# Will this change to a Trainium2 kernel pass its check?

The kernel runs 3 model parts in a row (whispd, granmoe, helium) on the 8 cores of one Trainium2 chip. It is written with Tile and Bass and kept as a source tree under src/, which a build step joins into one file. The check builds it, runs it in the instruction-level simulator with the race detector on, and compares the outputs with a reference. The source before the change passes.

## The change

~~~diff
--- a/src/pace.py
+++ b/src/pace.py
@@ -1,8 +1,9 @@
 STEPS = (
-    ("wcq.0", 5, ()),
-    ("wd0.3", 5, (("cross.mix_t", 1),)),
-    ("wg2.0", 5, (("mlp.part", 2),)),
-    ("wg2.2", 8, (("hand.act", 1), ("hand.dve", 1))),
+    ("wco.0", 5, ()),
+    ("wup.0", 5, (("kv.vals", 6),)),
+    ("wd0.0", 5, (("cross.mix_t", 1),)),
+    ("wd1.3", 5, (("mlp.part", 2),)),
+    ("wg2.0", 5, (("hand.act", 1), ("hand.dve", 1))),
 )
 def set(loads):
     steps, ahead = {name: (n, after) for name, n, after in STEPS}, loads[0].ahead
~~~

## Review

The change rewrites the table STEPS in src/pace.py: the entries wcq.0, wd0.3 and wg2.2 go, and wco.0, wup.0, wd0.0 and wd1.3 come in, with wg2.0 altered. What does set in src/pace.py do with the number and the pairs of each entry?

~~~text
$ cat -n src/pace.py | sed -n '1,60p'
1	STEPS = (
2	    ("wcq.0", 5, ()),
3	    ("wd0.3", 5, (("cross.mix_t", 1),)),
4	    ("wg2.0", 5, (("mlp.part", 2),)),
5	    ("wg2.2", 8, (("hand.act", 1), ("hand.dve", 1))),
6	)
7	def set(loads):
8	    steps, ahead = {name: (n, after) for name, n, after in STEPS}, loads[0].ahead
9	    for load in loads:
10	        ahead, after = steps.pop(load.name, (ahead, ()))
11	        load.ahead, load.after = ahead, (*after, *load.after)
12	    assert not steps, steps
~~~

The function set in src/pace.py walks loads in order, carries ahead forward from the last named entry, prepends the pairs to load.after, and asserts that each name exists. Where in src/ are ahead, after and pace set and used?

~~~text
$ grep -rnE 'ahead|\.after|pace|after=' src
src/pace.py:8:    steps, ahead = {name: (n, after) for name, n, after in STEPS}, loads[0].ahead
src/pace.py:10:        ahead, after = steps.pop(load.name, (ahead, ()))
src/pace.py:11:        load.ahead, load.after = ahead, (*after, *load.after)
src/schedule.py:1:from src import pace
src/schedule.py:15:    pace.set(every)
src/common/arena.py:2:from types import SimpleNamespace
src/common/arena.py:21:    t = SimpleNamespace()
src/common/stream.py:3:    def __init__(self, name, dst, src, after=(), ahead=RING):
src/common/stream.py:4:        self.name, self.dst, self.src, self.after, self.ahead = name, dst, src, after, ahead
src/common/stream.py:11:        for name, count in load.after:
src/common/stream.py:13:        for before in sorted({i - load.ahead, i - RING}):
src/common/context.py:1:from types import SimpleNamespace
src/common/context.py:17:        self.at = SimpleNamespace(
~~~

The grep showed that src/schedule.py line 15 calls pace.set and that src/common/stream.py lines 11 to 13 use after and ahead together with RING. How does src/common/stream.py turn the pairs and the number into waits?

~~~text
$ cat -n src/common/stream.py | sed -n '1,60p'
1	RING = 8
2	class Load:
3	    def __init__(self, name, dst, src, after=(), ahead=RING):
4	        self.name, self.dst, self.src, self.after, self.ahead = name, dst, src, after, ahead
5	def slot(k, i):
6	    return k.sem(f"stream.{i % RING}")
7	def complete(k, engine, i):
8	    engine.wait_ge(slot(k, i), 16 * (i // RING + 1))
9	def issue(k, loads, first=0, end=None):
10	    for i, load in list(enumerate(loads))[first:end]:
11	        for name, count in load.after:
12	            k.sp.wait_ge(k.sem(name), count)
13	        for before in sorted({i - load.ahead, i - RING}):
14	            if before >= 0:
15	                complete(k, k.sp, before)
16	        k.sp.dma_start(out=load.dst, in_=load.src).then_inc(slot(k, i), 16)
17	def need(k, engine, index, name):
18	    complete(k, engine, index[name])
~~~

Load i waits on the sync engine for its pairs, then for loads i minus ahead and i minus 8, and issues one DMA. In what order does src/schedule.py, whose line 15 calls pace.set, list the loads?

~~~text
$ cat -n src/schedule.py | sed -n '1,60p'
1	from src import pace
2	from src.common import consts, exchange, stream, tables, vectors, warm
3	from src.common.order import wait
4	from src.granmoe import combine, experts, fold
5	from src.granmoe import loads as granmoe_loads
6	from src.granmoe import tokens as granmoe_tokens
7	from src.helium import attend, cache, output
8	from src.helium import loads as helium_loads
9	from src.helium import qkv as helium_qkv
10	from src.helium import tokens as helium_tokens
11	from src.whispd import biases, cross_attn, cross_kv, cross_q, handover, loads, mlp, norms, out_proj, qkv, self_attn
12	NORM = 28
13	def emit(k):
14	    every = loads.weights(k) + granmoe_loads.weights(k) + helium_loads.caches(k) + helium_loads.weights(k)
15	    pace.set(every)
16	    index = {load.name: i for i, load in enumerate(every)}
17	    enter(k, every)
18	    whispd(k, index)
19	    granmoe(k, index)
20	    helium(k, index)
21	    settle(k)
22	def enter(k, every):
23	    stream.issue(k, every, 0, 1)
24	    vectors.fetch(k, k.sp, "gain", loads.group(k, "gain"))
25	    stream.issue(k, every, 1)
26	    tables.logs(k)
27	    k.locate()
28	    vectors.fetch(k, k.pool, "keys", loads.group(k, "keys"))
29	    consts.emit(k)
30	    consts.below_keys(k, 0, 3)
31	    vectors.fetch(k, k.pool, "values", loads.group(k, "values"))
32	    vectors.fetch(k, k.pool, "out", loads.below_x(k))
33	    exchange.meet(k)
34	    for name in ("cross", "mlp"):
35	        vectors.fetch(k, k.pool, name, loads.group(k, name))
36	    vectors.fetch(k, k.pool, "granmoe", granmoe_loads.vectors(k))
37	    vectors.fetch(k, k.pool, "helium", helium_loads.vectors(k))
38	def whispd(k, index):
39	    self_attention(k, index)
40	    cross_attention(k, index)
41	    feed_forward(k, index)
42	def self_attention(k, index):
43	    t = k.t
44	    wait(k, k.pe, ("consts.pool", 1), ("consts.dve", 2))
45	    warm.spin(k, 30, bank=3)
46	    norms.statistics(k, index)
47	    norms.normalize(k)
48	    cross_kv.turned(k, 0, index)
49	    cross_kv.lifted(k, 0)
50	    norms.first_gains(k)
51	    qkv.seed(k)
52	    biases.keys(k)
53	    norms.turn_in(k)
54	    cross_kv.product_keys(k, 0, index)
55	    cross_kv.keys_copied(k, 0)
56	    consts.below_keys(k, 3, 8)
57	    cross_kv.product_values(k, 0, index)
58	    cross_kv.values_copied(k, 0)
59	    qkv.queries(k, index)
60	    qkv.keys(k, index)
~~~

The list order is loads.weights, then granmoe, then helium. What does the rest of emit in src/schedule.py order?

~~~text
$ cat -n src/schedule.py | sed -n '60,139p'
60	    qkv.keys(k, index)
61	    cross_kv.turned(k, 1, index)
62	    cross_kv.lifted(k, 1)
63	    self_attn.scores(k)
64	    self_attn.maxima(k)
65	    consts.below_keys(k, 8, 12)
66	    qkv.values(k, index)
67	    self_attn.rows(k)
68	    biases.values(k)
69	    self_attn.shift(k)
70	    self_attn.mix(k)
71	    cross_kv.product_keys(k, 1, index)
72	    self_attn.turned(k)
73	    cross_kv.keys_copied(k, 1)
74	    out_proj.gather(k, "heads", t.mix_t, t.mix_all, ("self.dve", 7))
75	    source_tiles(k, index)
76	    out_proj.project(k, "heads", index, "wo", t.mix_all)
77	def source_tiles(k, index):
78	    for i in range(1, 6):
79	        if i < 5:
80	            cross_kv.turned(k, i + 1, index)
81	            cross_kv.lifted(k, i + 1)
82	        if i > 1:
83	            cross_kv.product_keys(k, i, index)
84	            cross_kv.keys_copied(k, i)
85	        cross_kv.product_values(k, i, index)
86	        cross_kv.values_copied(k, i)
87	        if i == 2:
88	            out_proj.seed_x(k, index)
89	        if i % 2:
90	            cross_kv.piece(k, i // 2)
91	        if i == 3:
92	            cross_q.seed(k)
93	            norms.other_gains(k)
94	def cross_attention(k, index):
95	    t = k.t
96	    wait(k, k.pe, ("kv.keys", 12))
97	    warm.spin(k, 24, bank=6)
98	    norms.before_cross(k)
99	    cross_q.emit(k, index)
100	    warm.spin(k, 8, bank=6)
101	    cross_attn.emit(k, lambda: out_proj.seed_bias(k))
102	    cross_attn.finish(k)
103	    out_proj.gather(k, "heads2", t.mix_t2, t.mix_all2, ("cross.mix_t", 1))
104	    warm.spin(k, 24, bank=3)
105	    mlp.seed(k)
106	    granmoe_tokens.gain(k)
107	    consts.emit_folds(k)
108	    cache.rotation(k)
109	    out_proj.project(k, "heads2", index, "wco", t.mix_all2)
110	def feed_forward(k, index):
111	    warm.spin(k, NORM, bank=3)
112	    norms.before_mlp(k)
113	    tables.gelu(k)
114	    mlp.up(k, index)
115	    mlp.quarter(k)
116	    tables.logs(k)
117	    mlp.down(k, index)
118	    handover.scatter(k)
119	    fold.expert(k, 0, index)
120	    handover.emit(k)
121	    fold.expert(k, 1, index)
122	def granmoe(k, index):
123	    cache.zeros(k)
124	    exchange.blank_elsewhere(k, k.t.y0, k.t.y0_rest, k.t.y1, k.t.y2)
125	    granmoe_tokens.spread(k)
126	    granmoe_tokens.factor(k)
127	    tables.silu(k)
128	    handover.rows(k)
129	    experts.emit(k, index)
130	    combine.part(k)
131	def helium(k, index):
132	    tables.logs(k)
133	    combine.scatter_helium(k)
134	    cache.keys(k, 0, index)
135	    cache.keys(k, 1, index)
136	    combine.gather_helium(k)
137	    cache.keys(k, 2, index)
138	    warm.spin(k, 16, bank=4)
139	    helium_tokens.emit(k)
~~~

The order of emission is now known: source_tiles, cross attention with wco, feed_forward with up and down, then granmoe and helium. What exact order and piece counts does src/whispd/loads.py give?

~~~text
$ cat -n src/whispd/loads.py | sed -n '1,60p'
1	from src.common.stream import Load
2	from src.common.vectors import as_row, by_partition
3	from src.whispd import config as c
4	GAINS = {"g_a": c.GAIN_A, "b_a": c.BIAS_A, "g_c": c.GAIN_C, "b_c": c.BIAS_C, "g_m": c.GAIN_M, "b_m": c.BIAS_M}
5	ROWS = {"b_q": c.B_Q, "b_k": c.B_K, "b_v": c.B_V, "b_ck": c.B_CK, "b_cv": c.B_CV, "b_cq": c.B_CQ, "b_co": c.B_CO, "b_up": c.B_UP, "b_down": c.B_DOWN}
6	def vector(k, name):
7	    src = k.ins["whispd_" + name]
8	    if name in GAINS:
9	        return k.t.gains_in[:, GAINS[name] : GAINS[name] + 6], by_partition(src[:], 6)
10	    return k.t.rows[0:1, ROWS[name] : ROWS[name] + src.shape[0]], as_row(src[:])
11	GROUPS = {
12	    "gain": ("g_a", "b_a"),
13	    "keys": ("b_q", "b_ck", "b_k"),
14	    "values": ("b_cv", "b_v"),
15	    "cross": ("g_c", "b_c", "b_cq"),
16	    "mlp": ("b_co", "g_m", "b_m", "b_up", "b_down"),
17	}
18	def group(k, name):
19	    return [vector(k, v) for v in GROUPS[name]]
20	def below_x(k):
21	    return [(k.t.x[96:97, i, :], as_row(k.ins["whispd_b_o"][:])) for i in range(2)]
22	def _rows(k, dst, name, pieces=1):
23	    w, src, n = getattr(k.t, dst), k.ins["whispd_" + name].rearrange("(p c) n -> p c n", c=6), 6 // pieces
24	    return [Load(f"{dst}.{i}", w[:, n * i : n * i + n, :], src[:, n * i : n * i + n, :]) for i in range(pieces)]
25	def weights(k):
26	    mem = k.ins["whispd_mem"].rearrange("(p i) d -> p i d", p=128)
27	    mem = [Load(f"mem.{a}", k.t.mem[:, a:b, :], mem[:, a:b, :]) for a, b in ((0, 1), (1, 3), (3, 6))]
28	    down = k.ins["whispd_w_down"].rearrange("(m p) n -> p m n", p=128)
29	    down = [Load(f"wdown.{m}", k.t.wdown[:, m, :], down[:, m, :]) for m in range(6)]
30	    return [
31	        Load("x", k.t.x[0:96], k.ins["whispd_x"].rearrange("(p r) d -> r p d", p=2)),
32	        mem[0],
33	        *_rows(k, "wck", "w_ck"),
34	        *_rows(k, "wcv", "w_cv"),
35	        *_rows(k, "wq", "w_q"),
36	        *_rows(k, "wk", "w_k"),
37	        mem[1],
38	        *_rows(k, "wv", "w_v"),
39	        mem[2],
40	        *_rows(k, "wo", "w_o", 6),
41	        *_rows(k, "wcq", "w_cq"),
42	        *_rows(k, "wco", "w_co", 6),
43	        *_rows(k, "wup", "w_up", 6),
44	        *down,
45	    ]
~~~

The list gives x at 0, mem.0 at 1, wck.0 to wk.0 at 2 to 5, mem.1 at 6, wv.0 at 7, mem.3 at 8, wo at 9 to 14, wcq.0 at 15, wco at 16 to 21, wup at 22 to 27 and wdown at 28 to 33. What order, names and destinations does src/granmoe/loads.py give?

~~~text
$ cat -n src/granmoe/loads.py | sed -n '1,40p'
1	from src.common.stream import Load
2	from src.granmoe.config import BLOCKS, EXPERTS
3	def vectors(k):
4	    gain = k.ins["granmoe_g_m"]
5	    rows = [(k.t.moe_gain_in[:, s : s + n], gain[f : f + 128 * n].rearrange("(p c) -> p c", c=n)) for s, f, n in BLOCKS]
6	    return rows + [(k.t.gates[:], k.ins["granmoe_gates"][:, :])]
7	def block(slot):
8	    return slot // 2 * 2
9	def weights(k):
10	    out = []
11	    for e in range(EXPERTS):
12	        for short, name in (("wg", "gate"), ("wu", "up")):
13	            src, dst = k.ins["granmoe_w_" + name], getattr(k.t, f"{short}{e}")
14	            for s, f, n in BLOCKS:
15	                rows = src[e, f : f + 128 * n, :].rearrange("(p c) n -> p c n", c=n)
16	                out += [Load(f"{short}{e}.{s + c}", dst[:, s + c : s + c + 2, :], rows[:, c : c + 2, :]) for c in range(0, n, 2)]
17	        rows, dst = k.ins["granmoe_w_down"][e].rearrange("(p c) n -> p c n", c=4), getattr(k.t, f"wd{e}")
18	        out += [Load(f"wd{e}.{c}", dst[:, c, :], rows[:, c, :]) for c in range(4)]
19	    return out
~~~

For each expert src/granmoe/loads.py lists gate pieces, up pieces and four wd pieces with no pairs of their own, so the pace table gives their only pairs. The new waits could now block or be met by two increments. Engine order around hand decides a blocked queue. What waits stand ahead of hand.act and hand.dve in src/whispd/handover.py?

~~~text
$ cat -n src/whispd/handover.py | sed -n '1,70p'
1	from src.common import exchange, warm
2	from src.common.matmul import chain
3	from src.common.order import wait
4	from src.granmoe.config import CHUNKS
5	from src.whispd.out_proj import HALVES
6	OWN, READ = 24, 128
7	READERS = (0, 1, 2, 3, 4, 5)
8	OTHERS = (5, 6, 7)
9	ARRIVED = exchange.EACH * len(READERS)
10	def _rows(rank, lo, hi):
11	    first = OWN * rank
12	    return max(first, lo), min(first + OWN, hi)
13	def _cut(k, dst, lo, hi):
14	    def of_rank(rank):
15	        a, b = _rows(rank, lo, hi)
16	        return (dst[a - lo : b - lo], k.t.own[a - OWN * rank : b - OWN * rank]) if a < b else None
17	    return of_rank
18	def scatter(k):
19	    t = k.t
20	    wait(k, k.pool, ("mlp.part", 2))
21	    exchange.within_half(k, "slices", lambda g, member: (t.slices[OWN * g : OWN * g + OWN], t.part[OWN * member : OWN * member + OWN]))
22	def emit(k):
23	    t = k.t
24	    warm.spin(k, 14, bank=4)
25	    exchange.landed(k, k.pe, "slices", exchange.WITHIN)
26	    wait(k, k.pe, ("consts.dve", 7))
27	    for s, (first, step) in enumerate(CHUNKS):
28	        last = chain(k.pe, k.ps[2][:, OWN * s : OWN * s + OWN], [(t.slices[:, first : first + 127 * step + 1 : step], t.fold24[:])], opens=s == 0)
29	    last.then_inc(k.sem("hand.pe"), 1)
30	    wait(k, k.dve, ("hand.pe", 1))
31	    k.dve.tensor_copy(out=t.own_t[:].rearrange("p s j -> p (s j)"), in_=k.ps[2][:, 0 : OWN * len(CHUNKS)]).then_inc(k.sem("hand.t"), 1)
32	    wait(k, k.pool, ("hand.t", 1))
33	    flat = lambda ap: ap.rearrange("p s j -> p (s j)")
34	    exchange.to_all(k, "y0t", lambda rank: (flat(t.y0_t[:, rank]), flat(t.own_t[:])) if rank in READERS else None)
35	    for bank, (_, lo, hi) in zip((3, 1), HALVES):
36	        chain(k.pe, k.ps[bank][0:OWN, 0 : hi - lo], [(t.fold24[:], t.slices[:, lo:hi])], opens=True).then_inc(k.sem("hand.pe"), 1)
37	    warm.spin(k, 40, bank=4)
38	    wait(k, k.act, ("hand.pe", 2))
39	    k.act.copy(out=t.own[:, 0:512], in_=k.ps[3][0:OWN, :]).then_inc(k.sem("hand.act"), 1)
40	    wait(k, k.dve, ("hand.pe", 3))
41	    k.dve.tensor_copy(out=t.own[:, 512:768], in_=k.ps[1][0:OWN, 0:256]).then_inc(k.sem("hand.dve"), 1)
42	def rows(k):
43	    wait(k, k.pool, ("hand.act", 1), ("hand.dve", 1), ("moe.hid", 3))
44	    exchange.to_root(k, "y0", _cut(k, k.t.y0, 0, READ))
45	    exchange.to_root(k, "y0_rest", _cut(k, k.t.y0_rest, READ, 192))
~~~

Handover.emit raises hand.act on act and hand.dve on dve after pe raises hand.pe, and src/schedule.py emits fold.expert for expert 0 before it (line 119) and for expert 1 after it (line 121). Which loads does src/granmoe/fold.py wait for, on which engine?

~~~text
$ cat -n src/granmoe/fold.py | sed -n '1,60p'
1	from src.common.kinds import ADD, FN, MUL
2	from src.common.order import wait
3	from src.common.stream import need
4	from src.granmoe.loads import block
5	REPEAT = 6
6	def matrix(k, e, m, index):
7	    t, w = k.t, ("wg", "wu")[m]
8	    rows = getattr(t, f"{w}{e}")
9	    need(k, k.act, index, f"{w}{e}.{block(REPEAT)}")
10	    need(k, k.dve, index, f"{w}{e}.{block(0)}")
11	    for c in (0, 1):
12	        n = 4 * e + 2 * m + c
13	        gain = lambda slot: t.moe_gain[:, slot : slot + 1]
14	        wait(k, k.act, ("moe.fd", max(n - 1, 0)), ("moe.gain", 1))
15	        k.act.activation(out=t.repeat[:, n % 2, :], in_=rows[:, REPEAT + c, :], func=FN.Copy, scale=gain(REPEAT + c)).then_inc(k.sem("moe.fa"), 1)
16	        wait(k, k.dve, ("moe.fa", n + 1), ("moe.gain", 1))
17	        k.dve.scalar_tensor_tensor(out=rows[:, c, :], in0=rows[:, c, :], scalar=gain(c), in1=t.repeat[:, n % 2, :], op0=MUL, op1=ADD).then_inc(k.sem("moe.fd"), 1)
18	def expert(k, e, index):
19	    for m in (0, 1):
20	        matrix(k, e, m, index)
~~~

Of the loads, the fold of expert 0 ahead of hand waits for wg0 and wu0 pieces alone, which src/granmoe/loads.py lists before wd0, so no load from wg2.0 on is needed there. Which lines of src/ use need, complete or the sync engine, and so decide what can wait on a held load?

~~~text
$ grep -rnE 'need\(|complete\(|k\.sp\b|nc\.sync|clear|tile_critical|engine_barrier|drain' src
src/main.py:23:        with tc.tile_critical(name="stack", done=done):
src/main.py:26:        nc.sync.dma_start(out=y0[0:128, :], in_=k.t.y0[:])
src/main.py:29:        nc.sync.dma_start(out=y2[:, :], in_=k.t.y2[:].rearrange("b r c -> b (r c)"))
src/schedule.py:24:    vectors.fetch(k, k.sp, "gain", loads.group(k, "gain"))
src/common/stream.py:7:def complete(k, engine, i):
src/common/stream.py:12:            k.sp.wait_ge(k.sem(name), count)
src/common/stream.py:15:                complete(k, k.sp, before)
src/common/stream.py:16:        k.sp.dma_start(out=load.dst, in_=load.src).then_inc(slot(k, i), 16)
src/common/stream.py:17:def need(k, engine, index, name):
src/common/stream.py:18:    complete(k, engine, index[name])
src/common/context.py:7:        self.pe, self.act, self.dve, self.pool, self.sp = nc.tensor, nc.scalar, nc.vector, nc.gpsimd, nc.sync
src/whispd/cross_q.py:14:    need(k, k.pe, index, "wcq.0")
src/whispd/cross_kv.py:17:    need(k, k.pe, index, f"mem.{(0, 1, 1, 3, 3, 3)[i]}")
src/whispd/cross_kv.py:27:        need(k, k.pe, index, "wck.0")
src/whispd/cross_kv.py:36:        need(k, k.pe, index, "wcv.0")
src/whispd/mlp.py:21:        need(k, k.pe, index, f"wup.{i}")
src/whispd/mlp.py:40:        need(k, k.pe, index, f"wdown.{i}")
src/whispd/out_proj.py:9:    need(k, k.pe, index, "x")
src/whispd/out_proj.py:24:        need(k, k.pe, index, f"{weights}.{i}")
src/whispd/qkv.py:16:    need(k, k.pe, index, "wq.0")
src/whispd/qkv.py:29:    need(k, pe, index, "wk.0")
src/whispd/qkv.py:37:    need(k, pe, index, "wv.0")
src/whispd/norms.py:11:    need(k, k.dve, index, "x")
src/granmoe/experts.py:24:                need(k, k.pe, index, f"{w}{e}.{block(slot)}")
src/granmoe/experts.py:57:                need(k, k.pe, index, f"wd{e}.{c}")
src/granmoe/fold.py:9:    need(k, k.act, index, f"{w}{e}.{block(REPEAT)}")
src/granmoe/fold.py:10:    need(k, k.dve, index, f"{w}{e}.{block(0)}")
src/helium/output.py:18:        need(k, k.pe, index, f"woh.{i}")
src/helium/cache.py:29:    need(k, k.pe, index, f"k_cache.{n}")
src/helium/attend.py:59:        need(k, k.pe, index, f"v_cache.{n}")
src/helium/qkv.py:17:        need(k, pe, index, name)
src/helium/qkv.py:24:        need(k, pe, index, f"wv_h.{i}")
~~~

Sync work in src/ is the loads, one vector fetch and the output stores of src/main.py lines 26 and 29. In src/whispd/mlp.py pe needs wup and wdown only. Which lines in src/ raise or await kv.vals, cross.mix_t, mlp.part, hand.act and hand.dve?

~~~text
$ grep -rnE 'kv\.vals|cross\.mix_t|mlp\.part"|hand\.act|hand\.dve' src
src/pace.py:3:    ("wd0.3", 5, (("cross.mix_t", 1),)),
src/pace.py:4:    ("wg2.0", 5, (("mlp.part", 2),)),
src/pace.py:5:    ("wg2.2", 8, (("hand.act", 1), ("hand.dve", 1))),
src/schedule.py:103:    out_proj.gather(k, "heads2", t.mix_t2, t.mix_all2, ("cross.mix_t", 1))
src/whispd/cross_attn.py:40:    wait(k, k.pe, ("cross.exp", u - 1) if u >= 2 else ("kv.vals", 6))
src/whispd/cross_attn.py:100:    k.dve.tensor_copy(out=t.mix_t2[:], in_=k.pb[2][0:32, 0:576]).then_inc(k.sem("cross.mix_t"), 1)
src/whispd/cross_kv.py:37:    wait(k, k.pe, ("kv.vals", max(i - 1, 0)), ("kv.mem_t", i + 1))
src/whispd/cross_kv.py:45:    k.act.copy(out=values(k.t, i)[:, :, 0:E], in_=by_head).then_inc(k.sem("kv.vals"), 1)
src/whispd/cross_kv.py:48:    wait(k, k.pool, ("kv.keys", 2 * hi), ("kv.vals", hi))
src/whispd/handover.py:20:    wait(k, k.pool, ("mlp.part", 2))
src/whispd/handover.py:39:    k.act.copy(out=t.own[:, 0:512], in_=k.ps[3][0:OWN, :]).then_inc(k.sem("hand.act"), 1)
src/whispd/handover.py:41:    k.dve.tensor_copy(out=t.own[:, 512:768], in_=k.ps[1][0:OWN, 0:256]).then_inc(k.sem("hand.dve"), 1)
src/whispd/handover.py:43:    wait(k, k.pool, ("hand.act", 1), ("hand.dve", 1), ("moe.hid", 3))
src/whispd/mlp.py:48:        k.dve.tensor_tensor(out=t.part[:, lo:hi], in0=k.ps[6 + bank][0:ROWS, 0 : hi - lo], in1=t.quarter_x[:, lo:hi], op=ADD).then_inc(k.sem("mlp.part"), 1)
src/whispd/norms.py:31:    wait(k, k.pe, ("kv.vals", 6))
src/granmoe/tokens.py:37:    wait(k, k.pe, ("moe.sq", 1), ("hand.act", 1))
src/granmoe/experts.py:16:            wait(k, k.pe, ("mlp.act", 2), ("mlp.part", 2))
src/granmoe/experts.py:45:    wait(k, k.pe, ("consts.dve", 9), ("hand.act", 1), ("hand.dve", 1))
~~~

The complete list shows kv.vals raised at src/whispd/cross_kv.py line 45 alone and the hand, cross and mlp counts at one line each. What loads stand ahead of that increment in src/whispd/cross_kv.py?

~~~text
$ cat -n src/whispd/cross_kv.py | sed -n '1,60p'
1	from src.common import exchange
2	from src.common.matmul import chain
3	from src.common.order import wait
4	from src.common.stream import need
5	from src.common.transpose import turn
6	from src.whispd import biases
7	from src.whispd.config import E, HEADS, WIDE
8	from src.whispd.qkv import pair_and_third
9	OWN = 6
10	PIECES = ((0, 2), (2, 4), (4, 6))
11	KEYS = (6, 0, 6, 5, 6, 5)
12	VALUES = (0, 2, 3, 2, 3, 2)
13	def values(t, i):
14	    return t.values_c[:, i, 0 : HEADS * WIDE].rearrange("p (h e) -> p h e", h=HEADS)
15	def turned(k, i, index):
16	    t = k.t
17	    need(k, k.pe, index, f"mem.{(0, 1, 1, 3, 3, 3)[i]}")
18	    wait(k, k.pe, ("kv.mem_t", i))
19	    turn(k.pe, [(k.pb[7][:, c * 128 : c * 128 + 128], t.mem[:, i, c:768:6]) for c in range(6)], t.ident).then_inc(k.sem("kv.turned"), 1)
20	def lifted(k, i):
21	    t = k.t
22	    wait(k, k.act, ("kv.turned", i + 1), ("kv.pv", max(i - 1, 0)))
23	    k.act.copy(out=t.mem_t[:, i % 2], in_=k.pb[7][:, 0:768].rearrange("p (c r) -> p c r", c=6)).then_inc(k.sem("kv.mem_t"), 1)
24	def product_keys(k, i, index):
25	    t, ps, mem_t = k.t, k.ps[KEYS[i]], k.t.mem_t[:, i % 2]
26	    if i == 0:
27	        need(k, k.pe, index, "wck.0")
28	        wait(k, k.pe, ("bias.dve", 2))
29	    wait(k, k.pe, ("kv.keys", max(2 * i - 2, 0)), ("kv.mem_t", i + 1))
30	    for n, (out, cols) in enumerate(pair_and_third(ps, 128)):
31	        last = chain(k.pe, out, [(t.wck[:, c, cols], mem_t[:, c, :]) for c in range(6)], opens=n == 0)
32	    last.then_inc(k.sem("kv.pk"), 1)
33	def product_values(k, i, index):
34	    t, mem_t = k.t, k.t.mem_t[:, i % 2]
35	    if i == 0:
36	        need(k, k.pe, index, "wcv.0")
37	    wait(k, k.pe, ("kv.vals", max(i - 1, 0)), ("kv.mem_t", i + 1))
38	    chain(k.pe, k.ps[VALUES[i]][:, 0:192], [(mem_t[:, c, :], t.wcv[:, c, :]) for c in range(6)], opens=True).then_inc(k.sem("kv.pv"), 1)
39	def keys_copied(k, i):
40	    wait(k, k.dve, ("kv.pk", i + 1), ("bias.dve", 2))
41	    biases.keys_out(k, k.t.keys_c[0:E, i], k.ps[KEYS[i]], 0, 128, k.sem("kv.keys"))
42	def values_copied(k, i):
43	    wait(k, k.act, ("kv.pv", i + 1))
44	    by_head = k.ps[VALUES[i]][:, 0:192].rearrange("r (h e) -> r h e", h=HEADS)
45	    k.act.copy(out=values(k.t, i)[:, :, 0:E], in_=by_head).then_inc(k.sem("kv.vals"), 1)
46	def piece(k, n):
47	    t, (lo, hi) = k.t, PIECES[n]
48	    wait(k, k.pool, ("kv.keys", 2 * hi), ("kv.vals", hi))
49	    flat = lambda ap: ap.rearrange("p i h e -> p (i h e)")
50	    exchange.across_halves(k, f"kv.in{n}", [
51	        (flat(t.keys_c[0:E, OWN + lo : OWN + hi]), flat(t.keys_c[0:E, lo:hi])),
52	        tuple(t.values_c[:, a + lo : a + hi].rearrange("p i w -> p (i w)") for a in (OWN, 0)),
53	    ])
~~~

In src/whispd/cross_kv.py pe needs mem, wck and wcv, and kv.vals is raised on act, once for each call. Does the changed kernel pass the build, the detector and the comparison?

## Verdict

1. The change moves sync waits: wup.0 (22) gains kv.vals 6; cross.mix_t moves from wd0.3 (45) to wd0.0 (42), mlp.part from wg2.0 (58) to wd1.3 (57), hand from wg2.2 (59) to wg2.0 (58). wcq.0 (15) falls back to 8 ahead; 5 ahead begins at wco.0 and holds to the end.
2. Counts: act alone raises kv.vals, six times (src/whispd/cross_kv.py line 45, src/schedule.py lines 58 and 86); dve raises cross.mix_t and mlp.part; hand.act and hand.dve have one line each. Load i still waits for i-8, so each slot stays ordered.
3. Blocking weighs most. kv.vals needs mem, wck, wcv and earlier qkv loads, at most index 8; cross.mix_t needs wo, wcq; mlp.part needs wco, wup, wdown, up to 33. Ahead of hand, fold.expert 0 needs wg0 and wu0, below 42; expert 1 follows. No cycle appears.
4. The detector's exact semaphore rule and any queue limit were not read; both stay open but likely harmless, since waits of the same form passed before.

Forecast: passes.

## The check

~~~text
tile_stack_whispd_granmoe_helium.py: 47 modules, 1706 lines
Relative error of output 0 in the simulator: 4.685e-03
Relative error of output 1 in the simulator: 5.407e-03
Relative error of output 2 in the simulator: 6.411e-03
1 passed
~~~

## What the pass rests on

The changed kernel passed, with relative errors of 4.685e-03, 5.407e-03 and 6.411e-03 on the three outputs. Safety rests among other things on the place of the hand pair in the load order: behind wu0, which src/granmoe/fold.py needs on act and dve before src/whispd/handover.py raises hand. Does the run stop when the pair stands at wu0.0?

Sync must issue wg0 and wu0 before it waits for hand.act and hand.dve. src/schedule.py emits fold.expert 0 at line 119 and handover.emit at line 120, so act needs wu0.6 and dve needs wu0.0 (src/granmoe/fold.py lines 9 and 10) ahead of handover.py lines 39 and 41. With the pair on wu0.0, sync holds load 38 until hand is raised, while act and dve hold hand until wu0 arrives. That cycle should leave the cores waiting for semaphores for ever.

~~~diff
--- a/src/pace.py
+++ b/src/pace.py
@@ -3,7 +3,7 @@
     ("wup.0", 5, (("kv.vals", 6),)),
     ("wd0.0", 5, (("cross.mix_t", 1),)),
     ("wd1.3", 5, (("mlp.part", 2),)),
-    ("wg2.0", 5, (("hand.act", 1), ("hand.dve", 1))),
+    ("wu0.0", 5, (("hand.act", 1), ("hand.dve", 1))),
 )
 def set(loads):
     steps, ahead = {name: (n, after) for name, n, after in STEPS}, loads[0].ahead
~~~

A deadlock, likely in the simulator run and not at the build: sync waits for hand.act at wu0.0, act waits on a stream slot for wu0.6 and dve on one for wu0.0.

~~~text
tile_stack_whispd_granmoe_helium.py: 47 modules, 1706 lines
E   concourse.bass_interp.DeadlockException: Deadlock detected!
Core 0 deadlocked waiting for Sem115 (hand.act), sem=0 is_ge 1 in I-322
Core 0 deadlocked waiting for Sem196 (hand.t), sem=0 is_ge 1 in I-13983
Core 0 deadlocked waiting for Sem107 (stream.1), sem=80 is_ge 96 in I-13946
Core 0 deadlocked waiting for Sem112 (stream.6), sem=64 is_ge 80 in I-13949
Core 0 deadlocked waiting for Sem201 (moe.lo), sem=0 is_ge 1 in I-25169
(cores stuck: [0, 1, 2, 3, 4, 5, 6, 7]; every core's waits and its program are in check.log)
1 failed
~~~

## Why

In src/pace.py the hand.act and hand.dve pair moves from wg2.2 to wg2.0, still behind every wg0 and wu0 load, and the check passed. src/schedule.py emits fold.expert 0 before handover.emit, and src/granmoe/fold.py makes act wait for wu0.6 and dve for wu0.0 before hand is raised. With the pair on wu0.0 the run deadlocked, with waits on hand.act, on stream.1 at 96 (load 41, wu0.6) and on stream.6 at 80 (load 38, wu0.0). The runs do not isolate the kv.vals, cross.mix_t and mlp.part waits, or the changed lookahead of wcq.0 and of the loads from wg2.2 on. In these runs the kernel held with the hand pair on a load behind wu0.6, and stopped with the pair on wu0.0, ahead of loads that act and dve awaited before raising hand.

Read before the verdict: src/pace.py:1-60, src/common/stream.py:1-60, src/schedule.py:1-60, src/schedule.py:60-139, src/whispd/loads.py:1-60, src/granmoe/loads.py:1-40, src/whispd/handover.py:1-70, src/granmoe/fold.py:1-60, src/whispd/cross_kv.py:1-60.
